# Will this change to a Trainium2 kernel pass its check?

The kernel runs 3 model parts in a row (pe, gru, lumina) on the 8 cores of one Trainium2 chip. It is written with Tile and Bass and kept as a source tree under src/, which a build step joins into one file. The check builds it, runs it in the instruction-level simulator with the race detector on, and compares the outputs with a reference. The source before the change passes.

## The change

~~~diff
--- /dev/null
+++ b/src/common/first.py
@@ -0,0 +1,19 @@
+from concourse import mybir
+from concourse.libnrt import get_dma_mask_from_physical, logical_to_physical_core_id
+from concourse.replica_groups import CoreAddress
+from src.common.exchange import ALL
+CORES, NODE = 8, 128
+def route(core):
+    rank = core % CORES
+    there = logical_to_physical_core_id(core - rank, 0)
+    return rank, CoreAddress.from_physical(there), get_dma_mask_from_physical(logical_to_physical_core_id(core, 0), there)
+def to_first(tc, sends, wholes):
+    total = len(sends) * sum(bin(route(core)[2]).count("1") for core in range(CORES))
+    with tc.collective(replica_groups=ALL, shared_outs=wholes, sems=1, stream="outputs") as cc:
+        for arm in tc.SwitchCoreId([mybir.EngineType.Pool], n=NODE):
+            rank, first, mask = route(arm.logical)
+            for place, source in sends:
+                cc.remote_dma(place(rank), source, remote_sem=cc.sems[0], pid=first.pnc, routing_id=first.rid, dma_engine_mask=mask)
+            if rank == 0:
+                cc.wait_inc(cc.sems[0], total, acquire=wholes)
+
--- a/src/gru/out.py
+++ b/src/gru/out.py
@@ -41,8 +41,10 @@
 def buffer(nc):
     return nc.dram_tensor("y1_all", [c.STEPS * 128, c.D], BF)
 def sends(t, buf):
-    out = [(buf[0:512, :], t["gyp"][:, :], "R (t i) f -> S (t R i) f", {"t": 4})]
+    rows = buf[:, :].rearrange("(t r i) f -> r t i f", t=c.STEPS, r=8)
+    out = [(lambda rank: rows[rank, 0:4], t["gyp"][:, :])]
     for g in range(2):
-        out.append((buf[512:768, c.OUT_W * g : c.OUT_W * g + c.OUT_W], t["gyl"][32 * g : 32 * g + 32, :], "R (t i) f -> S (t R i) f", {"t": 2}))
+        cols = slice(c.OUT_W * g, c.OUT_W * g + c.OUT_W)
+        out.append((lambda rank, cols=cols: rows[rank, 4:6, :, cols], t["gyl"][32 * g : 32 * g + 32, :]))
     return out
 
--- a/src/pe/out.py
+++ b/src/pe/out.py
@@ -3,9 +3,11 @@
 def buffers(nc):
     return nc.dram_tensor("y0_g", [c.ROWS - c.FIRST, c.D], BF), nc.dram_tensor("y0_e", [c.FIRST, c.D], BF)
 def sends_g(t, buf):
-    return [(buf[:, :], t["y_g"][:, :], "R (t i) f -> S (t R i) f", {"t": 6})]
+    place = lambda rank: buf[:, :].rearrange("(t r i) f -> r t i f", t=6, r=8)[rank]
+    return [(place, t["y_g"][:, :])]
 def sends_e(t, buf):
-    return [(buf[:, :], t["y_e"][:, :], "R (n m) f -> S (R m) (n f)", {"n": 2})]
+    place = lambda rank: buf[:, :].rearrange("(r m) (n f) -> r n m f", r=8, n=2)[rank]
+    return [(place, t["y_e"][:, :])]
 def store(nc, bufs, out, here):
     return (nc.sync.dma_start(out=out[c.FIRST :, :], in_=bufs[0][:, :], cond=here),
             nc.sync.dma_start(out=out[0 : c.FIRST, :], in_=bufs[1][:, :], cond=here))
--- a/src/schedule.py
+++ b/src/schedule.py
@@ -1,6 +1,7 @@
 from src.common import exchange, order
 from src.common.arena import BF, Arena
 from src.common.consts import Consts
+from src.common.first import to_first
 from src.common.stream import Stream
 from src.gru import out as gru_out
 from src.gru import section as gru_section
@@ -38,10 +39,10 @@
     every = mod.gather(tc, t)
     mlp_section.section(tc, a, t, k, ins, stream, tk, every)
     y0, y1 = pe_out.buffers(nc), gru_out.buffer(nc)
-    exchange.publish(tc, pe_out.sends_g(t, y0[0]), [y0[0][:, :]])
+    to_first(tc, pe_out.sends_g(t, y0[0]), [y0[0][:, :]])
     exchange.gather(tc, t["hn_all"][:, :, :, :], t["hn_own"][:, :, :], "R p q i -> S p R q i", hold=True,
                     body=lambda: gru_section.section(tc, a, t, k, ins, stream, tk, every))
-    exchange.publish(tc, pe_out.sends_e(t, y0[1]) + gru_out.sends(t, y1), [y0[1][:, :], y1[:, :]])
+    to_first(tc, pe_out.sends_e(t, y0[1]) + gru_out.sends(t, y1), [y0[1][:, :], y1[:, :]])
     sections.attend(tc, a, t, k, stream, tk)
     exchange.scatter(tc, [(t["lrecv"][:, :, :, :], t["lsend"][:, :, :, :])], "R p n S i -> S p n R i")
     sections.project(tc, a, t, k, stream, tk)
~~~

## Review

Nothing has been printed yet beyond the change itself, which replaces exchange.publish by to_first in src/schedule.py. What does src/schedule.py set up around the two changed sends, and what follows them before the outputs are stored?

~~~text
$ cat -n src/schedule.py | sed -n '1,75p'
1	from src.common import exchange, order
2	from src.common.arena import BF, Arena
3	from src.common.consts import Consts
4	from src.common.stream import Stream
5	from src.gru import out as gru_out
6	from src.gru import section as gru_section
7	from src.gru.plan import PLAN as GRU_PLAN
8	from src.lumina import mod, sections
9	from src.lumina import out as l_out
10	from src.lumina.plan import EARLY as LUMINA_EARLY
11	from src.lumina.plan import PLAN as LUMINA_PLAN
12	from src.pe import attention_true_max, back, front, load, mlp_section, qkv
13	from src.pe import out as pe_out
14	from src.pe.plan import PLAN as PE_PLAN
15	def run(tc, ins, outs):
16	    nc = tc.nc
17	    pid = nc.sync.partition_id()
18	    a = Arena(nc)
19	    k = Consts(tc, a)
20	    t = a.place(PE_PLAN)
21	    a.place(LUMINA_EARLY)
22	    a.place(GRU_PLAN)
23	    a.place(LUMINA_PLAN)
24	    load.own_rows(nc, t, ins, nc.scalar.partition_id())
25	    nc.vector.memset(t["ones"][:, :], 1.0)
26	    nc.vector.memset(t["V"][:, :, 64:128], 1.0)
27	    k.early(nc)
28	    qkv.frame(nc, t)
29	    stream = Stream(tc)
30	    def before_mix():
31	        tk = front.section(tc, a, t, k, ins, stream)
32	        tc.no_sync_barrier()
33	        attention_true_max.again(tc, a, t, k)
34	        k.late(nc)
35	        return tk
36	    tk = exchange.scatter(tc, [(t["recv_g"][:, :, :], t["send_g"][:, :, :]), (t["recv_e"][:, :, :], t["send_e"][:, :, :])], body=before_mix)
37	    back.section(tc, a, t, k, ins, stream, tk)
38	    every = mod.gather(tc, t)
39	    mlp_section.section(tc, a, t, k, ins, stream, tk, every)
40	    y0, y1 = pe_out.buffers(nc), gru_out.buffer(nc)
41	    exchange.publish(tc, pe_out.sends_g(t, y0[0]), [y0[0][:, :]])
42	    exchange.gather(tc, t["hn_all"][:, :, :, :], t["hn_own"][:, :, :], "R p q i -> S p R q i", hold=True,
43	                    body=lambda: gru_section.section(tc, a, t, k, ins, stream, tk, every))
44	    exchange.publish(tc, pe_out.sends_e(t, y0[1]) + gru_out.sends(t, y1), [y0[1][:, :], y1[:, :]])
45	    sections.attend(tc, a, t, k, stream, tk)
46	    exchange.scatter(tc, [(t["lrecv"][:, :, :, :], t["lsend"][:, :, :, :])], "R p n S i -> S p n R i")
47	    sections.project(tc, a, t, k, stream, tk)
48	    arrived = exchange.gather(tc, t["lh2_all"][:, :, :, :], t["lh2_own"][:, :, :], "R p q i -> S p R q i")
49	    for store in (*pe_out.store(nc, y0, outs[0], pid == 0), nc.sync.dma_start(out=outs[1][:, :], in_=y1[:, :], cond=pid == 0)):
50	        order.behind(tc, store, arrived, "output stores run beside lumina's MLP, not beside its exchanges")
51	    sections.feed_forward(tc, a, t, k, stream, tk)
52	    exchange.scatter(tc, [(t["lpr"][:, u, :], t[f"lps{u}"][:, :]) for u in range(2)], "R (S i) f -> S (R i) f")
53	    sections.finish(tc, a, t, k)
54	    l_out.send(tc, t)
55	    l_out.store(nc, t, outs[2])
~~~

Lines 41 and 44 publish y_g, y_e and the GRU rows; lines 49-50 store them on partition 0 behind `arrived`, outside the collective. The old exchange functions are not yet shown. How do publish, gather and scatter in src/common/exchange.py send, count and wait, and on which streams?

~~~text
$ cat -n src/common/exchange.py | sed -n '1,80p'
1	ALL = [list(range(8))]
2	def nothing():
3	    return None
4	def scatter(tc, pairs, pattern="R p S f -> S p R f", body=nothing):
5	    with tc.collective(replica_groups=ALL, shared_outs=[r for r, _ in pairs], sems=len(pairs)) as cc:
6	        made = body()
7	        for (recv, send), sem in zip(pairs, cc.sems):
8	            n = cc.remote_dma_broadcast_einops(recv, send, remote_sem=sem, rearrange=pattern)
9	            cc.wait_inc(sem, n, acquire=[recv])
10	    return made
11	def gather(tc, recv, send, pattern="R p f -> S p R f", hold=False, body=nothing):
12	    with tc.collective(replica_groups=ALL, shared_outs=[recv], sems=1) as cc:
13	        body()
14	        n = cc.remote_dma_broadcast_einops(recv, send, remote_sem=cc.sems[0], repeat=pattern)
15	        return cc.wait_inc(cc.sems[0], n, acquire=[recv], block_collective=hold)
16	def publish(tc, sends, wholes, stream="outputs"):
17	    with tc.collective(replica_groups=ALL, shared_outs=wholes, sems=1, stream=stream) as cc:
18	        n = 0
19	        for recv, send, pattern, sizes in sends:
20	            n += cc.remote_dma_broadcast_einops(recv, send, remote_sem=cc.sems[0], repeat=pattern, sizes=sizes)
21	        cc.wait_inc(cc.sems[0], n, acquire=wholes)
~~~

Lines 16-21 of src/common/exchange.py show publish broadcasting with a count n that the library returns, on stream "outputs", and each core announcing the arrivals with wait_inc. to_first computes its own total and calls wait_inc only where rank is 0. Where does the library define remote_dma, wait_inc, the collective, the route helpers and SwitchCoreId?

~~~text
$ grep -rnE 'def (remote_dma|wait_inc|collective|remote_dma_broadcast|SwitchCoreId|get_dma_mask_from_physical|logical_to_physical_core_id|from_physical|remote_dma_broadcast_einops|acquire|release|_?switch_core)|class (CoreAddress|.*[Cc]ollective)' lib/concourse
(library or docs, not printed)
~~~

The grep pointed to lib/concourse/tile.py, with the collective context at 603, wait_inc at 727, remote_dma at 1108 and SwitchCoreId at 2623. Open hazards: the count of increments, increments or writes that come before rank 0 enters, ordering on other cores, the bytes placed, and the Pool queue. What does wait_inc do at 727-800 with acquire and a wait inside one arm?

~~~text
$ cat -n lib/concourse/tile.py | sed -n '725,804p'
(library or docs, not printed)
~~~

The grep pointed to remote_dma in lib/concourse/tile.py at 1108; the context's waiting side is still to be weighed from lines 725-804. Which engine does remote_dma use, and how does it treat a source shape, a routing identifier, a mask and the count it adds, at lines 1059-1138?

~~~text
$ cat -n lib/concourse/tile.py | sed -n '1060,1139p'
(library or docs, not printed)
~~~

Lines 1108-1139 pass an explicit mask and an entry-barrier wait from _entry_barrier_wait_once; lines 727-782 say arms may announce different totals and the join pads the other arms. They did not show increments per send, nor in which blocks the entry wait falls. Where are the entry barrier, arms and padding decided?

~~~text
$ grep -rnE '_entry_barrier_wait_once|_entry_wait|def _touch|def _from_here|def _sent|barrier_signals\b.*=|pads|SwitchCoreId|def _announced|def _cores_here|dma_engine_mask|def __exit__' lib/concourse/tile.py
(library or docs, not printed)
~~~

The grep in lib/concourse/tile.py pointed to _entry_barrier_wait_once at 1416 and SwitchCoreId at 2623; it did not show what either decides. The rows and columns of the new placement hang on constants and source tiles. Where in src are y_g, y_e, gyp, gyl written, placed and read, and what are STEPS, OUT_W, FIRST and ROWS?

~~~text
$ grep -rnE '"?\b(y_g|y_e|gyp|gyl)\b|^(STEPS|OUT_W|FIRST|ROWS|D|CORES|NODE|[A-Z, _]*(STEPS|OUT_W|FIRST|ROWS)[A-Z, _]*) *=|stream="|remote_dma\(|SwitchCoreId' src
src/pe/config.py:1:ROWS, D, HEADS, HEAD, HIDDEN = 1280, 1024, 16, 64, 4096
src/pe/config.py:6:FIRST = 512
src/pe/config.py:8:STEPS, SEQ = 6, 16
src/pe/plan.py:65:    "y_g": ("D", 28672, (96, 1024), BF),
src/pe/plan.py:66:    "y_e": ("D", 30720, (128, 512), BF),
src/pe/mlp_section.py:43:        close(nc, a, s, done, "dve act pe", [(s.ge, ["hid", 0, 3]), (s.y, ["y_g"])], [every])
src/pe/out.py:6:    return [(buf[:, :], t["y_g"][:, :], "R (t i) f -> S (t R i) f", {"t": 6})]
src/pe/out.py:8:    return [(buf[:, :], t["y_e"][:, :], "R (n m) f -> S (R m) (n f)", {"n": 2})]
src/gru/drive.py:12:        last = nc.tensor.transpose(a.bank_bf(5, 96, at=96 * q), t["y_g"][:, 128 * q : 128 * q + 128], k.ident[0:96, 0:96])
src/gru/section.py:69:        ln.stats(nc, t, s, t["gyl"][:, :])
src/gru/config.py:1:D, STEPS, SEQ = 768, 6, 16
src/gru/config.py:5:OUT_W = 384
src/gru/plan.py:26:    "gyp": ("D", 61440, (64, 768), BF),
src/gru/plan.py:28:    "gyl": ("D", 14336, (128, 384), BF),
src/gru/load.py:28:    return [stream.load(nc.sync, t["gxl"][32 * g : 32 * g + 32, :], t["y_g"][64:96, c.OUT_W * (g % 2) : c.OUT_W * (g % 2) + c.OUT_W]) for g in range(4)]
src/gru/out.py:29:    s.rs.up(pool.tensor_tensor(out=t["gyp"][:, :], in0=t["y_g"][0:64, 0:768], in1=t["gb_o"][:, :], op=ALU.add))
src/gru/out.py:36:        s.yp.up(nc.vector.tensor_tensor(out=t["gyp"][:, at : at + w], in0=a.bank(bank, w, rows=slice(0, 64)), in1=t["gyp"][:, at : at + w], op=ALU.add))
src/gru/out.py:40:    s.yl.up(nc.vector.tensor_tensor(out=t["gyl"][:, :], in0=a.bank(6, c.OUT_W), in1=t["gxl"][:, :], op=ALU.add))
src/gru/out.py:44:    out = [(buf[0:512, :], t["gyp"][:, :], "R (t i) f -> S (t R i) f", {"t": 4})]
src/gru/out.py:46:        out.append((buf[512:768, c.OUT_W * g : c.OUT_W * g + c.OUT_W], t["gyl"][32 * g : 32 * g + 32, :], "R (t i) f -> S (t R i) f", {"t": 2}))
src/common/exchange.py:16:def publish(tc, sends, wholes, stream="outputs"):
src/lumina/proj.py:27:    s.xm.up(v.tensor_tensor(out=t["lxm"][:, :], in0=t["gyl"][:, :], in1=t["lt32"][:, :], op=ALU.add))
src/lumina/config.py:2:ROWS, OWN, W = 256, 32, 384
src/lumina/ln.py:25:    s.hr.up(norm.normalize(nc, t["lh1"][:, :], t["gyl"][:, :], t["lmv"][:, 0:1], t["lmv"][:, 2:3]))
~~~

The grep gave gyp (64, 768), gyl (128, 384), y_g (96, 1024), y_e (128, 512), STEPS 6, OUT_W 384, ROWS 1280, FIRST 512, which settle the row split. The earlier grep pointed to lib/concourse/bass_core_rust.pyi 242 for remote_dma. By how much does one send raise the remote semaphore, and must source and destination shapes agree?

~~~text
$ cat -n lib/concourse/bass_core_rust.pyi | sed -n '236,300p'
(library or docs, not printed)
~~~

Lines 242-254 of bass_core_rust.pyi are a bare signature and did not show the increment or shape rule. Open: count, entry wait per arm, padding of the other arms, Pool order. An earlier grep pointed to SwitchCoreId at lib/concourse/tile.py 2623. What are arm.logical, the permitted n, and the joined waits?

~~~text
$ cat -n lib/concourse/tile.py | sed -n '2623,2700p'
(library or docs, not printed)
~~~

Lines 2628-2650 allow n of 128, give node 0's numbering as arm.logical, dispatch only the named engines, and raise each collective slot to the maximum at the join. That settles the padding. The first grep of tile.py pointed to 1416 for the entry wait. Does each arm get one, and how are sends tracked?

~~~text
$ cat -n lib/concourse/tile.py | sed -n '1375,1452p'
(library or docs, not printed)
~~~

Lines 1416-1429 give the entry wait to the first operation in each basic block, so each arm that sends waits; the sends' own tracking shows nothing against this. Open: the increments per send and the shape rule. Which lines in the library count mask bits, raise the remote semaphore, or compare the two shapes of a remote DMA?

~~~text
$ grep -rnE 'dma_engine_mask.*(bit_count|count\(|bits|per|inc)|dma_engine_mask\)?\.bit_count|remote_sem.*(per engine|each engine|each DMA|once per|per DMA|popcount)|bit_count\(\)|popcount|(remote_dma|remote DMA).*(shape|element|same)' lib/concourse
(library or docs, not printed)
~~~

The grep showed quad_alltoall.py 427-433 adding mask bits per send; the shape rule stays unshown. A new hazard: ranks 1-7 announce no arrivals, so their next ready signal on "outputs" may reach a peer before it counted the last entry barrier. The first grep, over lib/concourse, pointed to collective at tile.py 2266: what keeps two entry barriers apart?

~~~text
$ cat -n lib/concourse/tile.py | sed -n '2282,2361p'
(library or docs, not printed)
~~~

Lines 2337-2347 of tile.py say that barrier semaphores belong to the replica groups in a stream, with two sets under alternate_barrier_sems. They did not show what keeps two entries apart when a core announces no arrivals, so that hazard stays open. Shape checks and the mask's definition also stay unread. Does the check report a semaphore race on the entry barrier of "outputs"?

## Verdict

1. The change replaces two publish calls, five broadcasts to eight cores in all, by point-to-point sends to rank 0, where alone wait_inc is announced.
2. Bytes: y_g (96, 1024), y_e (128, 512), gyp (64, 768) and two 32-row parts of gyl (plan lines) keep the row order of the old patterns. STEPS 6 and OUT_W 384 agree. Closed, except that the library's shape rule was not read.
3. Count: to_first multiplies sends by mask bits; quad_alltoall.py 427-433 counts alike. The mask function was not read, so this is likely right but open.
4. Unequal totals: tile.py 2645-2647 raises each slot to its maximum at the join. Each arm takes the entry wait in its own block (1416-1429). The stores are traced after that join. Closed by these lines, with the Pool order across the join not read.
5. Entry barrier, the heaviest risk: exchange.py 21 made every core wait for every peer's data, so its next ready signal on "outputs" followed each peer's entry wait. Ranks 1-7 now wait for no arrivals. Their next ready signal can likely reach a peer still counting the previous barrier, on the same semaphores (2337-2347), as no alternate set is asked for. The held gather (schedule.py 42) may separate the first pair if Pool keeps that order; the first step has high priority (2353), so it likely may move ahead. Open, and weighed as firing.

Forecast: semaphore race.

## The check

~~~text
tile_stack_pe_gru_lumina.py: 47 modules, 2064 lines
E   concourse.bass_interp.WorkerRaceCondition: Worker process crashed during simulation: 1 (exit code 1), 2 (exit code 1), 3 (exit code 1), 4 (exit code 1), 5 (exit code 1), 6 (exit code 1), 7 (exit code 1), 8 (exit code 1)
E   Worker 1 raised bass_rust.SemaphoreRace: core 7 (I-3923) increments semaphore 254:monotonic_254 from 16 to 18 and is ordered neither after Pool (I-2698)'s wait for it >= 16 nor after core 0 (I-2691) (incremented it to 2), core 3 (I-2691) (incremented it to 4), core 1 (I-2691) (incremented it to 6), core 4 (I-2691) (incremented it to 8), core 7 (I-2691) (incremented it to 10), core 2 (I-2691) (incremented it to 12), core 6 (I-2691) (incremented it to 14), core 5 (I-2691) (incremented it to 16), which that wait counted: on hardware it may land first and be what that wait saw instead.
E   (The other workers' errors are in this exception's `raised`, and on stderr.)
1 failed
~~~

## Finding the cause

Semaphore 254 counts to 16 at Pool's I-2698; core 7's I-3923 raises it to 18 with no order after that wait, so a later ready signal is likely the offender. The tile.py lines read name alternate_barrier_sems. Where does the library say what that option needs and how it mixes with collectives that lack it?

~~~text
$ grep -rnE 'alternate_barrier_sems|alternate barrier|barrier semaphores' lib/concourse/tile.py
(library or docs, not printed)
~~~

The grep pointed to lib/concourse/tile.py 2361-2370 for the option's purpose and 1998 for a stream used both with and without it. That leaves the exact precondition unread. What must the body guarantee by default, and what does alternate_barrier_sems demand instead, at lines 2361-2436?

~~~text
$ cat -n lib/concourse/tile.py | sed -n '2360,2437p'
(library or docs, not printed)
~~~

Lines 2363-2367 and 2417-2421 show the option meant for bodies whose transfers do not tie every core to every other; it takes two semaphore sets in turn. The run's instructions are not yet tied to a source line. Does check.log place I-2691, I-2698 or I-3923 in a file, or report other races?

~~~text
$ grep -rnE 'I-2691|I-2698|I-3923|src/|SemaphoreRace|RaceCondition' check.log
32:bass_rust.SemaphoreRace: core 2 (I-3923) increments semaphore 254:monotonic_254 from 18 to 20 and is ordered neither after Pool (I-2700)'s wait for it >= 16 nor after core 1 (I-2691) (incremented it to 2), core 3 (I-2691) (incremented it to 4), core 4 (I-2691) (incremented it to 6), core 7 (I-2691) (incremented it t
48:bass_rust.SemaphoreRace: core 1 (I-3923) increments semaphore 254:monotonic_254 from 18 to 20 and is ordered neither after Pool (I-2701)'s wait for it >= 16 nor after core 2 (I-2691) (incremented it to 2), core 3 (I-2691) (incremented it to 4), core 1 (I-2691) (incremented it to 6), core 4 (I-2691) (incremented it t
64:bass_rust.SemaphoreRace: core 1 (I-3923) increments semaphore 254:monotonic_254 from 18 to 20 and is ordered neither after Pool (I-2695)'s wait for it >= 16 nor after core 7 (I-2691) (incremented it to 2), core 3 (I-2691) (incremented it to 4), core 1 (I-2691) (incremented it to 6), core 4 (I-2691) (incremented it t
80:bass_rust.SemaphoreRace: core 1 (I-3923) increments semaphore 254:monotonic_254 from 18 to 20 and is ordered neither after Pool (I-2696)'s wait for it >= 16 nor after core 4 (I-2691) (incremented it to 2), core 3 (I-2691) (incremented it to 4), core 1 (I-2691) (incremented it to 6), core 7 (I-2691) (incremented it t
96:bass_rust.SemaphoreRace: core 1 (I-3923) increments semaphore 254:monotonic_254 from 18 to 20 and is ordered neither after Pool (I-2697)'s wait for it >= 16 nor after core 5 (I-2691) (incremented it to 2), core 3 (I-2691) (incremented it to 4), core 1 (I-2691) (incremented it to 6), core 4 (I-2691) (incremented it t
112:bass_rust.SemaphoreRace: core 1 (I-3923) increments semaphore 254:monotonic_254 from 18 to 20 and is ordered neither after Pool (I-2694)'s wait for it >= 16 nor after core 6 (I-2691) (incremented it to 2), core 3 (I-2691) (incremented it to 4), core 1 (I-2691) (incremented it to 6), core 4 (I-2691) (incremented it 
128:bass_rust.SemaphoreRace: core 7 (I-3923) increments semaphore 254:monotonic_254 from 16 to 18 and is ordered neither after Pool (I-2698)'s wait for it >= 16 nor after core 0 (I-2691) (incremented it to 2), core 3 (I-2691) (incremented it to 4), core 1 (I-2691) (incremented it to 6), core 4 (I-2691) (incremented it 
144:bass_rust.SemaphoreRace: core 1 (I-3923) increments semaphore 254:monotonic_254 from 18 to 20 and is ordered neither after Pool (I-2702)'s wait for it >= 16 nor after core 3 (I-2691) (incremented it to 2), core 1 (I-2691) (incremented it to 4), core 4 (I-2691) (incremented it to 6), core 7 (I-2691) (incremented it 
158:E   concourse.bass_interp.WorkerRaceCondition: Worker process crashed during simulation: 1 (exit code 1), 2 (exit code 1), 3 (exit code 1), 4 (exit code 1), 5 (exit code 1), 6 (exit code 1), 7 (exit code 1), 8 (exit code 1)
[cut]
~~~

The printed lines of check.log name the three instructions but place none of them in a source file. The two to_first collectives may share "outputs" with a later one. Which lines in src call exchange.publish, to_first or tc.collective, and with which stream?

~~~text
$ grep -rnE 'publish\(|to_first\(|tc\.collective\(|exchange\.(gather|scatter)\(|def send\(' src
src/schedule.py:37:    tk = exchange.scatter(tc, [(t["recv_g"][:, :, :], t["send_g"][:, :, :]), (t["recv_e"][:, :, :], t["send_e"][:, :, :])], body=before_mix)
src/schedule.py:42:    to_first(tc, pe_out.sends_g(t, y0[0]), [y0[0][:, :]])
src/schedule.py:43:    exchange.gather(tc, t["hn_all"][:, :, :, :], t["hn_own"][:, :, :], "R p q i -> S p R q i", hold=True,
src/schedule.py:45:    to_first(tc, pe_out.sends_e(t, y0[1]) + gru_out.sends(t, y1), [y0[1][:, :], y1[:, :]])
src/schedule.py:47:    exchange.scatter(tc, [(t["lrecv"][:, :, :, :], t["lsend"][:, :, :, :])], "R p n S i -> S p n R i")
src/schedule.py:49:    arrived = exchange.gather(tc, t["lh2_all"][:, :, :, :], t["lh2_own"][:, :, :], "R p q i -> S p R q i")
src/schedule.py:53:    exchange.scatter(tc, [(t["lpr"][:, u, :], t[f"lps{u}"][:, :]) for u in range(2)], "R (S i) f -> S (R i) f")
src/common/first.py:10:def to_first(tc, sends, wholes):
src/common/first.py:12:    with tc.collective(replica_groups=ALL, shared_outs=wholes, sems=1, stream="outputs") as cc:
src/common/exchange.py:5:    with tc.collective(replica_groups=ALL, shared_outs=[r for r, _ in pairs], sems=len(pairs)) as cc:
src/common/exchange.py:12:    with tc.collective(replica_groups=ALL, shared_outs=[recv], sems=1) as cc:
src/common/exchange.py:16:def publish(tc, sends, wholes, stream="outputs"):
src/common/exchange.py:17:    with tc.collective(replica_groups=ALL, shared_outs=wholes, sems=1, stream=stream) as cc:
src/lumina/mod.py:29:    exchange.gather(tc, every[:, :, :], t["modv"][0:65:32, :], "R p f -> S R p f")
src/lumina/out.py:3:def send(tc, t):
src/lumina/out.py:5:    exchange.publish(tc, sends, [t["lout"][:, :, :]], None)
~~~

Check.log lines 32-144 show workers refusing I-3923 against waits for 16 on semaphore 254, without naming source lines. The grep over src shows "outputs" opened in src/common/first.py 12 for to_first and in publish, whose remaining caller, src/lumina/out.py 5, passes None. Do two alternating barrier sets cure the race?

SemaphoreRace names semaphore 254, likely the entry barrier's. Eight I-2691 signals bring it to 16, and core 7's I-3923 adds 2 without being ordered after core 0's wait for 16. I-2691 is likely the ready signal of the to_first at src/schedule.py line 42, and I-3923 that of the one at line 45; both share stream "outputs". Before, wait_inc at src/common/exchange.py line 21 counted data from every peer on every core, so no core's second signal could precede a peer's first entry wait. In src/common/first.py wait_inc stands under rank == 0, so cores 1-7 announce no arrivals there that could hold back their next ready signal. The held gather between them did not supply the order. The set-off is the collective at first.py line 12, opened without alternate_barrier_sems.

~~~diff
--- a/src/common/first.py
+++ b/src/common/first.py
@@ -9,7 +9,7 @@
     return rank, CoreAddress.from_physical(there), get_dma_mask_from_physical(logical_to_physical_core_id(core, 0), there)
 def to_first(tc, sends, wholes):
     total = len(sends) * sum(bin(route(core)[2]).count("1") for core in range(CORES))
-    with tc.collective(replica_groups=ALL, shared_outs=wholes, sems=1, stream="outputs") as cc:
+    with tc.collective(replica_groups=ALL, shared_outs=wholes, sems=1, stream="outputs", alternate_barrier_sems=True) as cc:
         for arm in tc.SwitchCoreId([mybir.EngineType.Pool], n=NODE):
             rank, first, mask = route(arm.logical)
             for place, source in sends:
~~~

The check likely passes. The two to_first collectives then take different barrier semaphores, so the second ready signal cannot count toward the first entry wait, and rank 0 still waits for the full total before its stores. A remaining risk is an unread limit on barrier semaphores.

~~~text
tile_stack_pe_gru_lumina.py: 47 modules, 2064 lines
Relative error of output 0 in the simulator: 3.132e-03
Relative error of output 1 in the simulator: 4.552e-03
Relative error of output 2 in the simulator: 4.995e-03
1 passed
~~~

## Why

In src/common/first.py both to_first collectives first opened on stream "outputs" without alternate_barrier_sems, and wait_inc stood under rank == 0, so ranks 1-7 announced no arrivals there that could hold back their next ready signal. The first run raised SemaphoreRace: core 7's I-3923 took semaphore 254 from 16 to 18, ordered neither after Pool's I-2698 wait for 16 nor after the eight I-2691 increments. The printed output names no source lines; that I-2691 and I-3923 are the ready signals of the two collectives is likely. Adding alternate_barrier_sems=True was the only edit, and the check passed, with rank 0 still alone in announcing arrivals there. Of the three versions, the two successive "outputs" collectives passed when every core announced every peer's arrivals, or with that option set, and failed with neither.

Read before the verdict: src/schedule.py:1-75, src/common/exchange.py:1-80, lib/concourse/tile.py:725-804, lib/concourse/tile.py:1060-1139, lib/concourse/bass_core_rust.pyi:236-300, lib/concourse/tile.py:2623-2700, lib/concourse/tile.py:1375-1452, lib/concourse/tile.py:2282-2361.
